# Will this change to a Trainium2 kernel pass its check?

The kernel runs 3 model parts in a row (gemma, jetmoe, whisper) on the 8 cores of one Trainium2 chip. It is written with Tile and Bass and kept as a source tree under src/, which a build step joins into one file. The check builds it, runs it in the instruction-level simulator with the race detector on, and compares the outputs with a reference. The source before the change passes.

## The change

~~~diff
--- a/src/common/exchange.py
+++ b/src/common/exchange.py
@@ -1,10 +1,13 @@
+from concourse import mybir
+from concourse.replica_groups import get_cc_xor_peer_info
+Pool = mybir.EngineType.Pool
 ALL = [list(range(8))]
 SCATTER = "R (S a) d -> S (R a) d"
 GATHER = "R p f -> S p R f"
 GATHER_ROWS = "R (b a) n -> S (R a) (b n)"
 class Round:
-    def __init__(self, cc):
-        self.cc, self.free = cc, list(cc.sems)
+    def __init__(self, tc, cc):
+        self.tc, self.cc, self.free = tc, cc, list(cc.sems)
     def _send(self, out, in_, **pattern):
         sem = self.free.pop(0)
         n = self.cc.remote_dma_broadcast_einops(out, in_, remote_sem=sem, **pattern)
@@ -15,13 +18,25 @@
         return self._send(every, mine, repeat=GATHER)
     def gather_rows(self, every, mine, blocks):
         return self._send(every, mine, repeat=GATHER_ROWS, sizes={"b": blocks})
+    def to_first(self, every, mine):
+        sem = self.free.pop(0)
+        for arm in self.tc.SwitchCoreId([Pool]):
+            rank = arm.logical % 8
+            peers = {r: get_cc_xor_peer_info(arm.logical, rank ^ r, node_id_4=arm.node_id_4) for r in range(8) if r != rank}
+            if rank:
+                to = peers[0]
+                self.cc.remote_dma(
+                    every[:, rank], mine, remote_sem=sem, pid=to.peer_pid, routing_id=to.peer_routing_id, dma_engine_mask=to.peer_dma_mask)
+            else:
+                self.cc.wait_entry_barrier(synchronizes=[every])
+                self.cc.wait_inc(sem, sum(p.peer_dma_mask.bit_count() for p in peers.values()), acquire=[every])
 class Exchange:
     def __init__(self, tc):
         self.tc, self.context = tc, None
     def open(self, outs, sends):
         self.close()
         self.context = self.tc.collective(replica_groups=ALL, shared_outs=[t[:, :] if len(t.shape) == 2 else t[:] for t in outs], sems=sends)
-        self.current = Round(self.context.__enter__())
+        self.current = Round(self.tc, self.context.__enter__())
         return self.current
     def close(self):
         if self.context:
--- a/src/common/kernel.py
+++ b/src/common/kernel.py
@@ -3,6 +3,7 @@
 from src.common.arena import Arena, F32
 from src.common.consts import Consts
 from src.common.exchange import Exchange
+from src.common.order import mm
 from src.common.stream import Stream
 ACT = mybir.ActivationFunctionType
 ALU = mybir.AluOpType
@@ -22,8 +23,8 @@
         return self.arena.place(name, shape, dtype, at)
     def acc(self, shape, dtype=F32, ring=(0, 1, 2, 3)):
         return self.arena.bank(ring, shape, dtype)
-    def stat(self, shape):
-        return self.arena.bank((5,), shape, F32)
+    def fold(self, shape):
+        return self.arena.bank((4, 5), shape, F32)
     def tr(self, shape, dtype=mybir.dt.bfloat16, ring=(6, 7)):
         return self.arena.bank(ring, shape, dtype)
     def evac(self, out, in_):
@@ -36,4 +37,11 @@
         pairs = list(pairs)
         for n, (lhsT, rhs) in enumerate(pairs):
             self.nc.tensor.matmul(out, lhsT, rhs, start=n == 0, stop=n == len(pairs) - 1)
+    def steps(self, out, pairs, columns, every=6):
+        pairs = list(pairs)
+        for n, (lhsT, rhs) in enumerate(pairs):
+            self.nc.tensor.matmul(out, lhsT, rhs, start=n == 0, stop=n == len(pairs) - 1)
+            if n % every == every - 1 and n < len(pairs) - 1:
+                yield mm(every, columns)
+        yield mm((len(pairs) - 1) % every + 1, columns)
 
--- a/src/common/order.py
+++ b/src/common/order.py
@@ -7,13 +7,16 @@
         self.at = inf
 class Timeline:
     def __init__(self):
-        self.now, self.threads, self.stalls = 0.0, [], 0.0
+        self.now, self.threads, self.stalls, self.held = 0.0, [], 0.0, inf
     def spawn(self, stage, rank, delay=0.0):
         self.threads.append([self.now + delay, rank, stage])
     def fire(self, event, delay):
         event.at = self.now + delay
-    @staticmethod
-    def _ready(thread):
+    def hold(self, rank=inf):
+        self.held = rank
+    def _ready(self, thread):
+        if thread[1] >= self.held:
+            return inf
         return thread[0].at if isinstance(thread[0], Event) else thread[0]
     def run(self):
         while self.threads:
--- a/src/common/rows.py
+++ b/src/common/rows.py
@@ -17,29 +17,20 @@
         k.nc.tensor.matmul(
             out[:, 0:w], k.consts.fold_at(ROWS * b, out.shape[0]), recv[:, b * width : b * width + w],
             start=b == 0, stop=b == blocks - 1)
-def summed(k, recv, parts, blocks, width, columns, i):
-    ps = k.arena.bank((4,), [128, width], F32)
-    fold(k, ps[0:parts, :], recv, blocks, width, columns)
-    y = k.place("row_sum", [128, width], F32, at=1536 * (i % 2))
-    k.nc.vector.tensor_copy(y[0:parts, :], ps[0:parts, :])
-    return ps[0:parts, :], y[0:parts, :]
-def totals(k, parts, out, n):
-    p = out.shape[0]
-    ps = k.stat([128, 8])
-    k.nc.tensor.matmul(ps[0:p, 0:n], k.consts.same_row[0:p, 0:p], parts, start=True, stop=True)
-    if n > 1:
-        k.nc.vector.reduce_sum(out, ps[0:p, 0:n], axis=k.X)
-    else:
-        k.nc.vector.tensor_copy(out, ps[0:p, 0:1])
-def residual(k, new, ps, y, old, gain, st, width, eps):
+def totals(k, parts):
+    ps = k.tr([128, 1], F32)
+    p = parts[0].shape[0]
+    k.matmuls(ps[0:p, :], ((k.consts.same_row[0:p, 0:p], one) for one in parts))
+    return ps[0:p, :]
+def residual(k, new, y, old, gain, st, width, eps):
     nc, p = k.nc, new.shape[0]
     junk = k.place("row_junk", [128, y.shape[1]], BF16)
-    nc.scalar.activation(junk[0:p, :], ps, ACT.Square, accum_out=st[0:p, 0:1])
-    yield 0, 1000
-    totals(k, st[0:p, 0:1], st[0:p, 1:2], 1)
-    rstd(nc, st[0:p, 1:2], st[0:p, 1:2], width, eps)
-    nc.vector.scalar_tensor_tensor(y, y, st[0:p, 1:2], gain, ALU.mult, ALU.mult)
-    nc.vector.tensor_tensor(new, y, old, ALU.add)
+    nc.scalar.activation(junk[0:p, :], y, ACT.Square, accum_out=st[0:p, 0:1])
+    yield 0, 700
+    rstd(nc, st[0:p, 1:2], totals(k, [st[0:p, 0:1]]), width, eps)
+    t = k.place("row_sum", [128, y.shape[1]], F32)[0:p, :]
+    nc.vector.scalar_tensor_tensor(t, y, st[0:p, 1:2], gain, ALU.mult, ALU.mult)
+    nc.vector.tensor_tensor(new, t, old, ALU.add)
 def rms(k, h, x, st, cuts, width, eps):
     nc, p = k.nc, x.shape[0]
     junk = k.place("row_junk", [128, x.shape[1]], BF16)
@@ -47,9 +38,8 @@
         nc.vector.memset(st[0:p, 2 : 2 + len(cuts)], 0.0)
     for n, (q, a, b) in enumerate(cuts):
         nc.scalar.activation(junk[0:q, a:b], x[0:q, a:b], ACT.Square, accum_out=st[0:q, 2 + n : 3 + n])
-    yield 100, 3000
-    totals(k, st[0:p, 2 : 2 + len(cuts)], st[0:p, 5:6], len(cuts))
-    rstd(nc, st[0:p, 5:6], st[0:p, 5:6], width, eps)
+    yield 100, 2600
+    rstd(nc, st[0:p, 5:6], totals(k, [st[0:p, 2 + n : 3 + n] for n in range(len(cuts))]), width, eps)
     nc.vector.tensor_scalar(h, x, st[0:p, 5:6], None, ALU.mult)
 def shard(k, out, h, gain, blocks, width):
     nc, p, n = k.nc, h.shape[0], width // 128
--- a/src/common/stream.py
+++ b/src/common/stream.py
@@ -4,9 +4,14 @@
         self.nc, self.arena = nc, arena
         self.base, self.size = arena.spans[span]
         self.cursor = 0
-    def room(self, name, shape, dtype):
+    def restart(self):
+        self.cursor = 0
+    def room(self, name, shape, dtype, fill=False):
         t = self._next(name, shape, dtype)
-        self.nc.vector.memset(t[0:1, 0, 0:1], 0.0)
+        if fill:
+            self.nc.vector.memset(t[:], 0.0)
+        else:
+            self.nc.vector.memset(t[0:1, 0, 0:1], 0.0)
         return t
     def _next(self, name, shape, dtype):
         need = width(dtype)
--- a/src/gemma/ffn.py
+++ b/src/gemma/ffn.py
@@ -35,9 +35,8 @@
         banks = []
         for w in blocks[b]:
             ps = k.acc([128, TOK])
-            k.matmuls(ps[:, 0:n], ((w[:, kt, cut], moving(hT, kt, tiles)) for kt in range(KT)))
+            yield from k.steps(ps[:, 0:n], ((w[:, kt, cut], moving(hT, kt, tiles)) for kt in range(KT)), n)
             banks.append(ps)
-            yield mm(KT, n)
         t = k.place("g_gelu", [128, TOK], F32, at=2048 * (f % 2))
         nc.scalar.activation(t[:, 0:n], banks[0][:, 0:n], ACT.Gelu_apprx_tanh)
         nc.vector.tensor_tensor(hid[:, f, at], t[:, 0:n], banks[1][:, 0:n], ALU.mult)
--- a/src/gemma/front.py
+++ b/src/gemma/front.py
@@ -33,6 +33,9 @@
     nc.vector.memset(rows[:], 0.0)
     for name, at, n in (("gemma_g_a", 0, 18), ("gemma_g_m", 18, 18), ("jetmoe_g_m", 36, 16)):
         nc.scalar.dma_start(out=rows[at : at + n, :], in_=ins[name].rearrange("(k p) -> k p", p=128))
+    return rows
+def columns(k, rows):
+    nc = k.nc
     ps = k.tr([128, 54])
     nc.tensor.transpose(ps[:], rows[0:54, :], k.consts.ident[0:54, 0:54])
     cols = k.place("vec_cols", [128, 54], F32)
--- a/src/gemma/layer.py
+++ b/src/gemma/layer.py
@@ -27,9 +27,11 @@
         self.front.load(3)
         self.front.room()
         self.wo = s.load("g_o", [128, 2, D], BF16, k.ins["gemma_w_o"].rearrange("(k p) d -> p k d", p=128))
-        self.cols = front.gains(k)
+        self.gains = front.gains(k)
         self.tabs = qkv.tables(k, self.front.rs)
         self.mask = attention.mask(k)
+    def prepare(self):
+        self.cols = front.columns(self.k, self.gains)
     def load_ffn(self):
         self.blocks, self.down = ffn.load_hidden(self.k), ffn.load_down(self.k)
     def attend(self, round1):
--- a/src/gemma/stages.py
+++ b/src/gemma/stages.py
@@ -5,7 +5,8 @@
     def __init__(self, k):
         self.k = k
         place = lambda name, dtype, bytes_: [k.place(name, [PARTS, WIDTH], dtype, at=bytes_ * i) for i in range(4)]
-        self.x, self.x1, self.y0 = k.place("g_own", [PARTS, 4, WIDTH], BF16), place("g_x1", F32, 1536), place("g_y0", BF16, 768)
+        self.x, self.y0 = (k.place(n, [PARTS, 4, WIDTH], BF16) for n in ("g_own", "g_y0"))
+        self.x1 = place("g_x1", F32, 1536)
         self.st = [k.place("g_row", [128, 8], F32, at=32 * i) for i in range(8)]
         self.gain = {}
         for n, name in enumerate(("a2", "m2")):
@@ -17,12 +18,14 @@
             rows.spread(k, g, k.ins[f"gemma_g_{name}"], BLOCKS, WIDTH)
             k.nc.vector.tensor_scalar_add(g[0:PARTS, :], g[0:PARTS, :], 1.0)
     def summed(self, i, recv):
-        return rows.summed(self.k, recv, PARTS, BLOCKS, WIDTH, D, i)
+        ps = self.k.fold([128, WIDTH])[0:PARTS, :]
+        rows.fold(self.k, ps, recv, BLOCKS, WIDTH, D)
+        return ps
     def middle(self, i, recv, cols, send):
         k = self.k
         new = self.x1[i][0:PARTS, :]
         y = self.summed(i, recv)
-        yield from rows.residual(k, new, *y, self.x[0:PARTS, i, :], self.gain["a2"][0:PARTS, :], self.st[i], D, EPS)
+        yield from rows.residual(k, new, y, self.x[0:PARTS, i, :], self.gain["a2"][0:PARTS, :], self.st[i], D, EPS)
         h = k.place("g_h", [128, WIDTH], BF16, at=768 * (i % 2))
         yield from rows.rms(k, h[0:PARTS, :], new, self.st[i], [(PARTS, 0, WIDTH)], D, EPS)
         yield 100, 1800
@@ -30,9 +33,7 @@
         rows.shard(k, out[:], h[0:PARTS, :], cols.rearrange("p (b j) -> p j b", b=BLOCKS), BLOCKS, WIDTH)
         send(out[:])
     def last(self, i, recv):
-        k = self.k
-        new = self.x1[i][0:PARTS, :]
         y = self.summed(i, recv)
-        yield from rows.residual(k, new, *y, new, self.gain["m2"][0:PARTS, :], self.st[4 + i], D, EPS)
-        k.nc.vector.tensor_copy(self.y0[i][0:PARTS, :], new)
+        yield from rows.residual(
+            self.k, self.y0[0:PARTS, i, :], y, self.x1[i][0:PARTS, :], self.gain["m2"][0:PARTS, :], self.st[4 + i], D, EPS)
 
--- a/src/jetmoe/gates.py
+++ b/src/jetmoe/gates.py
@@ -18,7 +18,7 @@
         tri = k.place("m_tri", [128, 2, 128], BF16)
         nc.vector.tensor_scalar(tri[:, 0, :], c.ramp[:, 0:128], c.row[:, 0:1], None, ALU.is_ge)
         nc.vector.memset(tri[:, 1, :], 1.0)
-        ps = k.stat([128, 8])
+        ps = k.tr([128, 8], F32)
         nc.tensor.matmul(ps[:, 0:TT], tri[:, 0, :], own[:], start=True, stop=False)
         nc.tensor.matmul(ps[:, 0:TT], tri[:, 1, :], before[:], start=False, stop=True)
         nc.vector.tensor_tensor(pos[:], ps[:, 0:TT], m[:], ALU.mult)
--- a/src/jetmoe/layer.py
+++ b/src/jetmoe/layer.py
@@ -8,29 +8,34 @@
 class JetMoe:
     def __init__(self, k, gemma):
         self.k, self.gemma = k, gemma
-        self.gain = gemma.cols[:, 36:54]
         self.h_all = k.place("m_h_all", [128, TT, 2304], BF16)
         self.send = [k.place("send", [128, D], BF16, at=4608 * (i % 2)) for i in range(TT)]
         self.recv = [k.place("recv", [128, D], BF16, at=4608 * i) for i in range(TT)]
         self.hsT = [k.place(f"m_hsT{m}", [128, 512], BF16) for m in range(2)]
-        self.y1 = [k.place("g_own", [PARTS, WIDTH], BF16, at=768 * i) for i in range(TT)]
+        self.y1 = k.place("g_own", [PARTS, TT, WIDTH], BF16)
         self.ready = [Event() for _ in range(TT)]
         self.finished = [Event() for _ in range(TT)]
         self.shared = [Event() for _ in range(TT)]
+    @property
+    def gain(self):
+        return self.gemma.cols[:, 36:54]
     def load(self):
         k = self.k
         self.w = shared.load(k)
         self.blocks, self.down = experts.load(k)
+        k.stream.restart()
         self.sd = shared.load_down(k)
     def take_over(self, round2):
         k, g = self.k, self.gemma
         def stage(i, landed, recv):
             landed()
+            k.line.hold(8)
             yield from g.rows.last(i, recv)
-            x = g.rows.y0[i][0:PARTS, :]
+            x = g.rows.y0[0:PARTS, i, :]
             h = k.place("g_h", [128, WIDTH], BF16, at=768 * (i % 2))
             yield from rows.rms(k, h[0:PARTS, :], x, g.rows.st[4 + i], CUTS, D, EPS)
             arrived = round2.gather_rows(self.h_all[:, i, :], h[0:PARTS, :], BLOCKS)
+            k.line.hold()
             yield 100, GATHERED
             arrived()
             k.line.fire(self.ready[i], 0)
@@ -41,7 +46,7 @@
             yield self.shared[i - 1]
         yield from shared.tile(self.k, self.h_all, i, self.gain, self.w, self.hsT)
         self.k.line.fire(self.shared[i], 0)
-    def main(self, round3, after, before):
+    def main(self, round3, sent):
         k = self.k
         hgT = k.place("m_hgT", [128, KT, CAP], BF16)
         hid = k.place("m_hidT", [128, FT, CAP], BF16)
@@ -49,22 +54,22 @@
         y = [k.place("m_y", [128, D], BF16, at=4096 * m) for m in range(2)]
         yield self.ready[TT - 1]
         yield from dispatch.taken(k, self.h_all, self.slots, self.gain, hgT)
-        for event in (self.shared[TT - 1], *before):
-            yield event
+        yield self.shared[TT - 1]
         yield from experts.hidden(k, hgT, self.blocks, hid)
         yield from experts.shrink(k, hid, self.down, yT, y)
         exchange = round3()
         for i in range(TT):
             yield from combine.tile(k, i, self.slots, y, self.hsT, self.sd, self.send[i])
             landed = exchange.scatter(self.recv[i][:], self.send[i][:])
-            k.line.spawn(self.finish(i, landed, exchange, after), rank=1 if i == 0 else 6, delay=SCATTERED)
-    def finish(self, i, landed, exchange, after):
+            if i == 0:
+                sent()
+            k.line.spawn(self.finish(i, landed), rank=1 if i == 0 else 6, delay=SCATTERED)
+    def finish(self, i, landed):
         k = self.k
         landed()
-        ps = k.arena.bank((4,), [128, WIDTH], k.float32)
-        rows.fold(k, ps[0:PARTS, :], self.recv[i], BLOCKS, WIDTH, D)
-        k.nc.vector.tensor_tensor(self.y1[i][0:PARTS, :], ps[0:PARTS, :], self.gemma.rows.y0[i][0:PARTS, :], ALU.add)
+        ps = k.fold([128, WIDTH])[0:PARTS, :]
+        rows.fold(k, ps, self.recv[i], BLOCKS, WIDTH, D)
+        k.nc.vector.tensor_tensor(self.y1[0:PARTS, i, :], ps, self.gemma.rows.y0[0:PARTS, i, :], ALU.add)
         yield 800
         k.line.fire(self.finished[i], 0)
-        k.line.spawn(after(exchange, i), rank=9)
 
--- a/src/plan.py
+++ b/src/plan.py
@@ -1,19 +1,19 @@
 from src.common.arena import KB, SBUF_BYTES
 CONSTS = (
     ("c_ramp", 1024), ("c_row", 32), ("c_ident", 256), ("c_ident32", 512), ("c_fold", 480), ("c_fold0", 480), ("c_fold1", 480),
-    ("c_same", 512), ("vec_rows", 256), ("vec_cols", 256), ("w_rows", 256), ("w_cols", 384), ("w_bv", 640), ("w_bias", 2304),
+    ("c_same", 512), ("vec_cols", 256), ("w_cols", 384), ("w_bv", 640), ("w_bias", 2304),
 )
 ROWS = (
-    ("g_own", 3072), ("g_x1", 6144), ("g_y0", 3072), ("g_gain", 1536), ("g_row", 256), ("g_h", 1536), ("g_shard", 1152), ("row_junk", 768), ("row_sum", 3072),
+    ("g_own", 3072), ("g_x1", 6144), ("g_y0", 3072), ("g_gain", 1536), ("g_row", 256), ("g_h", 1536), ("g_shard", 1152), ("row_junk", 768), ("row_sum", 1536),
     ("g_stat", 32),
 )
 SLOTS = (("m_small", 512), ("m_pick", 1280), ("m_back0", 1024), ("m_back1", 1024), ("m_hsT0", 1024), ("m_hsT1", 1024))
 ATTENTION = (
     ("g_qT", 2048), ("g_kT", 2048), ("g_v", 2048), ("g_mixT", 2048), ("cosT", 2048), ("sinT", 2048), ("cos_in", 1024), ("sin_in", 1024),
-    ("g_rot", 4096), ("g_th", 3072), ("g_p", 3072), ("g_pT", 1536), ("g_cs", 1024), ("g_soft", 128), ("c_mask", 1536),
+    ("g_rot", 4096), ("g_th", 3072), ("g_p", 3072), ("g_pT", 1536), ("g_cs", 1024), ("g_soft", 128),
 )
-FFN = (("g_hid", 9216), ("g_gelu", 4096), ("m_tri", 512), ("m_scaled", 1280), ("m_hT", 8192), ("m_hs", 704), ("m_silu", 1408))
-EXPERT = (("m_hgT", 5120), ("m_hidT", 7040), ("m_yT", 5120), ("m_y", 8192), ("m_act", 1280))
+FFN = (("g_hid", 9216), ("g_gelu", 4096), ("gap", 8320), ("m_tri", 512), ("m_scaled", 1280), ("m_hs", 704), ("m_silu", 1408))
+EXPERT = (("m_hgT", 5120), ("m_hidT", 7040), ("m_y", 8192), ("m_act", 1280))
 WHISPER = (
     ("w_x", 1536), ("w_hT", 1920), ("w_qT", 576), ("w_kT", 576), ("w_v", 640), ("w_sc", 1920), ("w_p", 3072), ("w_pT", 2304), ("w_mix", 640),
     ("w_mixT", 576), ("w_part", 2560), ("w_hid", 960), ("w_small", 512), ("w_st", 64), ("w_tail", 192), ("w_mask", 384),
@@ -35,6 +35,10 @@
     )
     for region in regions:
         at = max(stack(s, at, items) for items in region)
+    s["c_mask"] = (s["m_hsT0"][0], 1536)
+    s["vec_rows"], s["w_rows"] = (s["send"][0], 256), (s["send"][0] + 256, 256)
+    s["m_hT"], s["m_yT"] = (s["m_y"][0], 8192), (s["m_hgT"][0], 5120)
+    s["every_y1"] = (s["send"][0], 9216 + 18432)
     s["g_junk"] = (s["g_rot"][0], 4608)
     s["ring"] = (at, (SBUF_BYTES - at) // 64 * 64)
     return s
--- a/src/schedule.py
+++ b/src/schedule.py
@@ -3,17 +3,23 @@
 from src.common.arena import BF16
 from src.common.kernel import Kernel
 from src.common.order import Timeline
+from src.gemma.config import BLOCKS, PARTS, WIDTH
 from src.gemma.layer import Gemma
 from src.jetmoe.gates import Slots
 from src.jetmoe.layer import JetMoe
 from src.plan import sbuf_map
 from src.whisper.layer import SENDS, Whisper
 E = mybir.EngineType
-def store(k, exchange, rows, at, out, natural):
-    landed = exchange.gather_rows(natural[:, :], rows[0:96, :], 6)
-    yield 0, 20000
-    landed()
-    k.nc.sync.dma_start(out=out[at : at + 128, :], in_=natural[:, 0 : out.shape[1]])
+def collected(k, exchange, mine, every, out):
+    columns = out.shape[1]
+    exchange.to_first(every[0:PARTS], mine[0:PARTS])
+    k.nc.gpsimd.tensor_copy(every[0:PARTS, 0], mine[0:PARTS])
+    for b in range(BLOCKS):
+        w = min(WIDTH, columns - b * WIDTH)
+        for i in range(4):
+            rows = out[i * 128 : (i + 1) * 128, b * WIDTH : b * WIDTH + w].rearrange("(r a) n -> a r n", a=16)
+            k.nc.sync.dma_start(out=rows, in_=every[b * 16 : b * 16 + 16, :, i, 0:w])
+    yield 0
 def run(tc, ins, outs):
     with ExitStack() as stack:
         k = Kernel(tc, stack, sbuf_map(), ins, outs)
@@ -28,23 +34,29 @@
         moe = JetMoe(k, gemma)
         moe.load()
         whisper.load()
+        every_y0 = k.stream.room("every_y0", [128, 8, 4, WIDTH], BF16, fill=True)
         rounds = k.exchange
-        natural = [[k.nc.dram_tensor(f"y{n}_{i}", [128, 2304], BF16) for i in range(4)] for n in range(2)]
         def main():
+            yield from whisper.memory.turn()
             whisper.prepare()
             yield from whisper.remember()
+            gemma.prepare()
             yield from gemma.attend(rounds.open([*gemma.recv[0:4], gemma.hT], 8))
             slots.make(k)
             moe.slots = slots
             yield from gemma.inner()
-            second = rounds.open([*gemma.recv[4:8], moe.h_all, *natural[0]], 12)
+            second = rounds.open([*gemma.recv[4:8], moe.h_all], 8)
             yield from gemma.outer(second, moe.take_over(second))
-            for i in range(4):
-                k.line.spawn(store(k, second, gemma.rows.y0[i], i * 128, outs[0], natural[0][i]), rank=4, delay=50000)
-            third = lambda: rounds.open([*moe.recv, *whisper.buffers, *natural[1]], 8 + SENDS)
-            yield from moe.main(third, lambda exchange, i: store(k, exchange, moe.y1[i], i * 128, outs[1], natural[1][i]), [])
+            third = lambda: rounds.open([*moe.recv, whisper.h_all[0], every_y0], 6)
+            yield from moe.main(third, lambda: k.line.spawn(collected(k, rounds.current, gemma.rows.y0, every_y0, outs[0]), rank=4))
             yield moe.finished[0]
-            yield from whisper.main(rounds.current, moe.y1[0])
+            yield from whisper.main(rounds.current, last_round, moe.y1[0:64, 0, :])
+        def last_round():
+            yield moe.finished[3]
+            every_y1 = k.place("every_y1", [128, 8, 4, WIDTH], BF16)
+            k.nc.gpsimd.memset(every_y1[:], 0.0)
+            rounds.open([*whisper.buffers, every_y1], SENDS + 1)
+            yield from collected(k, rounds.current, moe.y1, every_y1, outs[1])
         k.line.spawn(main(), rank=5)
         with tc.manual_schedule(engines={E.PE, E.Pool}):
             k.line.run()
--- a/src/whisper/cross.py
+++ b/src/whisper/cross.py
@@ -20,7 +20,7 @@
     weights = {}
     def scores(h):
         at = slice(64 * (h % 2), 64 * (h % 2) + 64)
-        halves = [k.acc([128, 384]) for _ in range(2)]
+        halves = [k.arena.bank((0, 1, 2, 4), [128, 384], F32) for _ in range(2)]
         for c, ps in enumerate(halves):
             nc.tensor.matmul(ps[0:TOK, :], qT[at, h // 2, :], kT[at, h // 2, c * 384 : c * 384 + 384], start=True, stop=True)
             nc.vector.reduce_max(tmp[0:TOK, h, c : c + 1], ps[0:TOK, :], axis=k.X)
@@ -32,7 +32,7 @@
                 p[0:TOK, c * 384 : c * 384 + 384], ps[0:TOK, :], ACT.Exp, scale=SCALE, bias=tmp[0:TOK, h, 2:3],
                 accum_out=tmp[0:TOK, h, c : c + 1])
         nc.vector.tensor_tensor(st[0:TOK, 1, h : h + 1], tmp[0:TOK, h, 0:1], tmp[0:TOK, h, 1:2], ALU.add)
-    op = k.arena.bank((5,), [128, MINE], F32)
+    op = k.arena.bank((3,), [128, MINE], F32)
     scores(0)
     for h in range(HEADS):
         if h + 1 < HEADS:
--- a/src/whisper/layer.py
+++ b/src/whisper/layer.py
@@ -3,7 +3,7 @@
 from src.common.order import Event
 from src.whisper import cross, ffn, memory, selfattn, steps, vectors
 from src.whisper.config import BLOCKS, CUTS, D, HIDDEN, PARTS, WIDTH
-SCATTERED, GATHERED, SENDS = 5000, 5000, 8
+SCATTERED, GATHERED, SENDS = 5000, 5000, 7
 class Whisper:
     def __init__(self, k):
         self.k = k
@@ -23,7 +23,6 @@
     def prepare(self):
         self.cols = vectors.columns(self.k, *self.raw)
     def remember(self):
-        yield from self.memory.turn()
         yield from self.memory.keys(self.cols)
         yield from self.memory.values()
         self.k.line.fire(self.remembered, 0)
@@ -45,7 +44,7 @@
         ps = steps.summed(k, self.recv[n], columns)
         k.nc.vector.tensor_tensor(new, ps, new, ALU.add)
         yield 1500
-    def main(self, exchange, y1):
+    def main(self, exchange, last_round, y1):
         k, c = self.k, self.cols
         nc = k.nc
         mask = selfattn.mask(k)
@@ -56,6 +55,8 @@
             nc.vector.tensor_copy(xs[0][0:p, a:b], y1[0:p, a:b])
         yield from self.gathered(exchange, 0, xs[0], st[0], c["g_a"], c["b_a"])
         yield from selfattn.attend(k, k.hT, self.w, c, mask)
+        yield from last_round()
+        exchange = k.exchange.current
         part = steps.product(k, selfattn.pairs(k, k.mixT, self.wo), 640)
         yield from self.scattered(exchange, 0, part, 640, xs[0], self.bias["b_o"], xs[1])
         yield from self.gathered(exchange, 1, xs[1], st[1], c["g_c"], c["b_c"])
--- a/src/whisper/steps.py
+++ b/src/whisper/steps.py
@@ -8,7 +8,7 @@
     nc.scalar.activation(junk[0:p, :], x, ACT.Square, accum_out=st[0:p, 0:1])
     nc.vector.reduce_sum(st[0:p, 1:2], x, axis=k.X)
     yield 100, 700
-    ps = k.stat([128, 8])
+    ps = k.tr([128, 2], F32)
     nc.tensor.matmul(ps[0:p, 0:2], k.consts.same_row[0:p, 0:p], st[0:p, 0:2], start=True, stop=True)
     mean, r, square = st[0:p, 4:5], st[0:p, 5:6], st[0:p, 6:7]
     nc.vector.tensor_scalar(mean, ps[0:p, 1:2], 1.0 / D, None, ALU.mult)
@@ -46,7 +46,7 @@
         k.evac(part[0:TOK, c : c + CHUNK], ps[0:TOK, :])
     return part
 def summed(k, recv, columns):
-    out = k.arena.bank((4,), [128, WIDTH], F32)[0:PARTS, :]
+    out = k.fold([128, WIDTH])[0:PARTS, :]
     if columns == D:
         rows.fold(k, out, recv, BLOCKS, WIDTH, D)
         return out
~~~

## Review

The diff adds Stream.restart, which sets cursor to 0, and a fill option on Stream.room; JetMoe.load calls restart between experts.load and shared.load_down. How does src/common/stream.py turn the cursor into an address in the ring, and does anything in it wrap or guard a second use of the same bytes?

~~~text
$ cat -n src/common/stream.py | sed -n '1,60p'
1	from src.common.arena import width
2	class Stream:
3	    def __init__(self, nc, arena, span):
4	        self.nc, self.arena = nc, arena
5	        self.base, self.size = arena.spans[span]
6	        self.cursor = 0
7	    def room(self, name, shape, dtype):
8	        t = self._next(name, shape, dtype)
9	        self.nc.vector.memset(t[0:1, 0, 0:1], 0.0)
10	        return t
11	    def _next(self, name, shape, dtype):
12	        need = width(dtype)
13	        for n in shape[1:]:
14	            need *= n
15	        need = (need + 63) // 64 * 64
16	        if self.cursor + need > self.size:
17	            self.cursor = 0
18	        t = self.arena.raw(name, shape, dtype, self.base + self.cursor)
19	        self.cursor += need
20	        return t
21	    def load(self, name, shape, dtype, *sources):
22	        t = self._next(name, shape, dtype)
23	        for s in sources:
24	            out, in_ = s if isinstance(s, tuple) else (lambda t: t[: shape[0]], s)
25	            self.nc.sync.dma_start(out=out(t), in_=in_)
26	        return t
~~~

The cursor is added to the ring base and wraps to 0 when a tile does not fit; only _next places it, through arena.raw. Restart therefore places the next tile at the ring base, over whatever was streamed there first. In src/schedule.py, which the diff edits, in what order are the streamed loads issued?

~~~text
$ cat -n src/schedule.py | sed -n '1,60p'
1	from contextlib import ExitStack
2	from concourse import mybir
3	from src.common.arena import BF16
4	from src.common.kernel import Kernel
5	from src.common.order import Timeline
6	from src.gemma.layer import Gemma
7	from src.jetmoe.gates import Slots
8	from src.jetmoe.layer import JetMoe
9	from src.plan import sbuf_map
10	from src.whisper.layer import SENDS, Whisper
11	E = mybir.EngineType
12	def store(k, exchange, rows, at, out, natural):
13	    landed = exchange.gather_rows(natural[:, :], rows[0:96, :], 6)
14	    yield 0, 20000
15	    landed()
16	    k.nc.sync.dma_start(out=out[at : at + 128, :], in_=natural[:, 0 : out.shape[1]])
17	def run(tc, ins, outs):
18	    with ExitStack() as stack:
19	        k = Kernel(tc, stack, sbuf_map(), ins, outs)
20	        k.line = Timeline()
21	        gemma, whisper = Gemma(k), Whisper(k)
22	        whisper.load_vectors()
23	        gemma.rows.load()
24	        slots = Slots(k)
25	        whisper.memory.load()
26	        gemma.load()
27	        gemma.load_ffn()
28	        moe = JetMoe(k, gemma)
29	        moe.load()
30	        whisper.load()
31	        rounds = k.exchange
32	        natural = [[k.nc.dram_tensor(f"y{n}_{i}", [128, 2304], BF16) for i in range(4)] for n in range(2)]
33	        def main():
34	            whisper.prepare()
35	            yield from whisper.remember()
36	            yield from gemma.attend(rounds.open([*gemma.recv[0:4], gemma.hT], 8))
37	            slots.make(k)
38	            moe.slots = slots
39	            yield from gemma.inner()
40	            second = rounds.open([*gemma.recv[4:8], moe.h_all, *natural[0]], 12)
41	            yield from gemma.outer(second, moe.take_over(second))
42	            for i in range(4):
43	                k.line.spawn(store(k, second, gemma.rows.y0[i], i * 128, outs[0], natural[0][i]), rank=4, delay=50000)
44	            third = lambda: rounds.open([*moe.recv, *whisper.buffers, *natural[1]], 8 + SENDS)
45	            yield from moe.main(third, lambda exchange, i: store(k, exchange, moe.y1[i], i * 128, outs[1], natural[1][i]), [])
46	            yield moe.finished[0]
47	            yield from whisper.main(rounds.current, moe.y1[0])
48	        k.line.spawn(main(), rank=5)
49	        with tc.manual_schedule(engines={E.PE, E.Pool}):
50	            k.line.run()
51	            rounds.close()
52	        print(f"PE timeline: {k.line.now / 1e3:.0f} us, waiting {k.line.stalls / 1e3:.0f} us")
~~~

The diff to src/plan.py also moves c_mask, vec_rows, w_rows, m_hT and m_yT onto bytes of other spans and adds every_y1 over send and recv. Which regions of sbuf_map follow each other, and where does the ring begin?

~~~text
$ cat -n src/plan.py | sed -n '1,50p'
1	from src.common.arena import KB, SBUF_BYTES
2	CONSTS = (
3	    ("c_ramp", 1024), ("c_row", 32), ("c_ident", 256), ("c_ident32", 512), ("c_fold", 480), ("c_fold0", 480), ("c_fold1", 480),
4	    ("c_same", 512), ("vec_rows", 256), ("vec_cols", 256), ("w_rows", 256), ("w_cols", 384), ("w_bv", 640), ("w_bias", 2304),
5	)
6	ROWS = (
7	    ("g_own", 3072), ("g_x1", 6144), ("g_y0", 3072), ("g_gain", 1536), ("g_row", 256), ("g_h", 1536), ("g_shard", 1152), ("row_junk", 768), ("row_sum", 3072),
8	    ("g_stat", 32),
9	)
10	SLOTS = (("m_small", 512), ("m_pick", 1280), ("m_back0", 1024), ("m_back1", 1024), ("m_hsT0", 1024), ("m_hsT1", 1024))
11	ATTENTION = (
12	    ("g_qT", 2048), ("g_kT", 2048), ("g_v", 2048), ("g_mixT", 2048), ("cosT", 2048), ("sinT", 2048), ("cos_in", 1024), ("sin_in", 1024),
13	    ("g_rot", 4096), ("g_th", 3072), ("g_p", 3072), ("g_pT", 1536), ("g_cs", 1024), ("g_soft", 128), ("c_mask", 1536),
14	)
15	FFN = (("g_hid", 9216), ("g_gelu", 4096), ("m_tri", 512), ("m_scaled", 1280), ("m_hT", 8192), ("m_hs", 704), ("m_silu", 1408))
16	EXPERT = (("m_hgT", 5120), ("m_hidT", 7040), ("m_yT", 5120), ("m_y", 8192), ("m_act", 1280))
17	WHISPER = (
18	    ("w_x", 1536), ("w_hT", 1920), ("w_qT", 576), ("w_kT", 576), ("w_v", 640), ("w_sc", 1920), ("w_p", 3072), ("w_pT", 2304), ("w_mix", 640),
19	    ("w_mixT", 576), ("w_part", 2560), ("w_hid", 960), ("w_small", 512), ("w_st", 64), ("w_tail", 192), ("w_mask", 384),
20	)
21	TRAFFIC = (("w_h", 3 * 3072), ("w_recv", 3 * 2560), ("w_every", 512))
22	def stack(spans, base, items):
23	    for name, size in items:
24	        spans[name] = (base, size)
25	        base += (size + 31) // 32 * 32
26	    return base
27	def sbuf_map():
28	    s = {}
29	    at = 0
30	    for items in (CONSTS, ROWS, SLOTS, (("w_ckT", 4608), ("w_cv", 3840), ("send", 9216), ("recv", 18432))):
31	        at = stack(s, at, items)
32	    regions = (
33	        ((("g_hT", 18432),), (("m_h_all", 18432),), TRAFFIC),
34	        (ATTENTION, FFN, EXPERT, WHISPER, (("c_tmp", 1024), ("c_tmp2", 32), ("g_junk", 4608))),
35	    )
36	    for region in regions:
37	        at = max(stack(s, at, items) for items in region)
38	    s["g_junk"] = (s["g_rot"][0], 4608)
39	    s["ring"] = (at, (SBUF_BYTES - at) // 64 * 64)
40	    return s
~~~

The setup issues whisper.memory, gemma, moe and whisper loads, then the added every_y0 room; the region stack puts the ring after the maximum of the phases. Who else loads or rooms through the stream, and with which shapes?

~~~text
$ grep -rnE 's\.load\(|stream|\.room\(|\.load\(|def load|raw\(' src
src/jetmoe/experts.py:5:def load(k):
src/jetmoe/experts.py:11:            pair.append(k.stream.load(f"m_{name}", [128, KT, BLOCK], BF16, src))
src/jetmoe/experts.py:15:        down.append(k.stream.load("m_down", [128, FT, BLOCK], BF16, src))
src/jetmoe/layer.py:20:    def load(self):
src/jetmoe/layer.py:22:        self.w = shared.load(k)
src/jetmoe/layer.py:23:        self.blocks, self.down = experts.load(k)
src/jetmoe/shared.py:5:def load(k):
src/jetmoe/shared.py:8:    return k.stream.load("s_gu", [128, KT, 2, SHARED], BF16, *w)
src/jetmoe/shared.py:9:def load_down(k):
src/jetmoe/shared.py:10:    return [k.stream.load("s_sd", [n, D], BF16, k.ins["jetmoe_w_sd"][at : at + n, :]) for at, n in SHARED_TILES]
src/whisper/selfattn.py:6:def load(k):
src/whisper/selfattn.py:7:    w = {n: k.stream.load(f"w_{n}", [128, KT, MINE], BF16, k.ins[f"whisper_w_{n}"].rearrange("(k p) f -> p k f", p=128)) for n in "qkv"}
src/whisper/selfattn.py:9:    o = k.stream.load(
src/whisper/cross.py:6:def load(k):
src/whisper/cross.py:7:    q = k.stream.load("w_cq", [128, KT, MINE], BF16, k.ins["whisper_w_cq"].rearrange("(k p) f -> p k f", p=128))
src/whisper/cross.py:9:    o = k.stream.load(
src/whisper/layer.py:16:    def load(self):
src/whisper/layer.py:18:        self.w, self.wo = selfattn.load(k)
src/whisper/layer.py:19:        self.wcq, self.wco = cross.load(k)
src/whisper/layer.py:20:        self.up, self.down = ffn.load(k)
src/whisper/layer.py:21:    def load_vectors(self):
src/whisper/layer.py:22:        self.raw, self.bias = vectors.load(self.k), vectors.over_rows(self.k)
src/whisper/vectors.py:6:def load(k):
src/whisper/memory.py:11:    def load(self):
src/whisper/memory.py:12:        k, s = self.k, self.k.stream
src/whisper/memory.py:13:        self.mem = s.load("mem", [128, RT, D], BF16, k.ins["whisper_mem"].rearrange("(f p) d -> p f d", p=128))
src/whisper/memory.py:14:        self.w = [s.load(f"w_{n}", [128, KT, MINE], BF16, k.ins[f"whisper_w_{n}"].rearrange("(k p) f -> p k f", p=128)) for n in ("ck", "cv")]
src/whisper/memory.py:15:        self.memT = s.room("memT", [128, KT, FRAMES], BF16)
src/whisper/ffn.py:4:def load(k):
src/whisper/ffn.py:5:    up = k.stream.load("w_up", [128, KT, HIDDEN], BF16, k.ins["whisper_w_up"].rearrange("(k p) f -> p k f", p=128))
src/whisper/ffn.py:6:    down = k.stream.load("w_down", [128, FT, D], BF16, k.ins["whisper_w_down"].rearrange("(f p) d -> p f d", p=128))
src/schedule.py:23:        gemma.rows.load()
src/schedule.py:25:        whisper.memory.load()
src/schedule.py:26:        gemma.load()
src/schedule.py:29:        moe.load()
src/schedule.py:30:        whisper.load()
src/gemma/stages.py:13:    def load(self):
src/gemma/layer.py:19:    def load(self):
src/gemma/layer.py:20:        k, s = self.k, self.k.stream
src/gemma/layer.py:21:        w = lambda n: s.load(f"g_{n}", [128, KT, 256], BF16, k.ins[f"gemma_w_{n}"].rearrange("(k p) f -> p k f", p=128))
(61 lines in all)
~~~

_next hands each address to arena.raw. In src/common/arena.py, how do raw, place and bank tell Tile that two names share bytes or a bank?

~~~text
$ cat -n src/common/arena.py | sed -n '1,70p'
1	import concourse.bass as bass
2	from concourse import mybir
3	F32 = mybir.dt.float32
4	BF16 = mybir.dt.bfloat16
5	I32 = mybir.dt.int32
6	KB = 1024
7	SBUF_BYTES = 206 * KB
8	BANK = 2 * KB
9	def width(dtype):
10	    return 2 if dtype == BF16 else 4
11	class Arena:
12	    def __init__(self, tc, stack, spans):
13	        self.tc, self.spans = tc, spans
14	        self.pool = stack.enter_context(tc.tile_pool(name="arena", bufs=1))
15	        self.banks = stack.enter_context(tc.tile_pool(name="banks", bufs=1, space=bass.MemoryType.PSUM))
16	        self.turn = {}
17	        self.count = 0
18	    def place(self, name, shape, dtype, at=0):
19	        offset, size = self.spans[name]
20	        need = width(dtype)
21	        for n in shape[1:]:
22	            need *= n
23	        assert at + need <= size, f"{name}: {at} + {need} > {size}"
24	        assert offset + size <= SBUF_BYTES, f"{name} ends at {offset + size}"
25	        return self.raw(name, shape, dtype, offset + at)
26	    def raw(self, name, shape, dtype, offset):
27	        self.count += 1
28	        full = [128, *shape[1:]]
29	        t = self.pool.tile(full, dtype, name=f"{name}_{self.count}", offset=offset)
30	        return t
31	    def bank(self, ring, shape, dtype=F32):
32	        i = self.turn.get(ring, 0)
33	        self.turn[ring] = i + 1
34	        self.count += 1
35	        return self.banks.tile([128, *shape[1:]], dtype, name=f"ps{self.count}", offset=ring[i % len(ring)] * BANK)
~~~

arena.raw gives every tile an explicit offset in one pool; the grep printed 40 of its 61 lines, cut off at gemma/layer.py:21. The diff puts vec_rows and w_rows in the span send. When does Gemma allocate send, recv and its other tiles, and which streamed tiles does it load or room?

~~~text
$ cat -n src/gemma/layer.py | sed -n '1,80p'
1	from src.common.arena import BF16
2	from src.common.order import Event
3	from src.gemma import attention, ffn, front, qkv, stages
4	from src.gemma.config import BLOCKS, D, FT, KT, TT
5	SCATTERED, GATHERED = 9000, 9000
6	class Gemma:
7	    def __init__(self, k):
8	        self.k = k
9	        self.front, self.rows = front.Front(k), stages.Rows(k)
10	        self.qT, self.kT = (k.place(n, [128, 2, 512], BF16) for n in ("g_qT", "g_kT"))
11	        self.v = k.place("g_v", [128, TT, 256], BF16)
12	        self.mixT = k.place("g_mixT", [128, 2, 512], BF16)
13	        self.hid = k.place("g_hid", [128, FT, 512], BF16)
14	        self.send = [k.place("send", [128, D], BF16, at=4608 * (i % 2)) for i in range(8)]
15	        self.recv = [k.place("recv", [128, D], BF16, at=4608 * (i % 4)) for i in range(8)]
16	        self.hT = k.place("g_hT", [128, TT, 8, 288], BF16)
17	        self.ready = [Event() for _ in range(TT)]
18	        self.done = [Event() for _ in range(TT)]
19	    def load(self):
20	        k, s = self.k, self.k.stream
21	        w = lambda n: s.load(f"g_{n}", [128, KT, 256], BF16, k.ins[f"gemma_w_{n}"].rearrange("(k p) f -> p k f", p=128))
22	        self.front.load(0)
23	        self.wv = w("v")
24	        self.front.load(1)
25	        self.wk, self.wq = w("k"), w("q")
26	        self.front.load(2)
27	        self.front.load(3)
28	        self.front.room()
29	        self.wo = s.load("g_o", [128, 2, D], BF16, k.ins["gemma_w_o"].rearrange("(k p) d -> p k d", p=128))
30	        self.cols = front.gains(k)
31	        self.tabs = qkv.tables(k, self.front.rs)
32	        self.mask = attention.mask(k)
33	    def load_ffn(self):
34	        self.blocks, self.down = ffn.load_hidden(self.k), ffn.load_down(self.k)
35	    def attend(self, round1):
36	        k, f = self.k, self.front
37	        p = {}
38	        def tile(i):
39	            f.stats(i)
40	            yield from f.transpose(i, self.cols)
41	            yield from qkv.values(k, self.wv, f.xT[i // 2], i, self.v)
42	            qkv.table(k, self.tabs, f.rs, i)
43	            yield 500
44	        def group(g):
45	            for w, out in ((self.wk, self.kT), (self.wq, self.qT)):
46	                yield from qkv.rotated(k, w, f.xT[g], self.tabs, g, out)
47	        def rows_out(i):
48	            attention.mix(k, p[i], self.v, f.rs, i, self.mixT)
49	            yield 1000
50	            yield from ffn.to_rows(k, self.mixT, [self.wo[:, 0, :], self.wo[:, 1, :]], i, self.send[i])
51	            landed = round1.scatter(self.recv[i][:], self.send[i][:])
52	            k.line.spawn(self.middle(i, landed, round1), rank=1, delay=SCATTERED)
53	        yield from tile(0)
54	        yield from tile(1)
55	        yield from group(0)
56	        for i in (0, 1):
57	            p[i] = attention.weights(k, self.qT, self.kT, self.mask, i)
58	            yield 300
59	        yield from tile(2)
60	        yield from tile(3)
61	        yield from rows_out(0)
62	        yield from rows_out(1)
63	        yield from group(1)
64	        for i in (2, 3):
65	            p[i] = attention.weights(k, self.qT, self.kT, self.mask, i)
66	            yield 500, 3000 * (i == 3)
67	        yield from rows_out(2)
68	        yield from rows_out(3)
69	    def middle(self, i, landed, round1):
70	        k = self.k
71	        landed()
72	        arrivals = []
73	        send = lambda shard: arrivals.append(round1.gather(self.hT[:, i], shard))
74	        yield from self.rows.middle(i, self.recv[i], self.cols[:, 18:36], send)
75	        yield 300, GATHERED
76	        arrivals[0]()
77	        k.line.fire(self.ready[i], 0)
78	    def inner(self):
79	        args = (self.k, self.hT, self.blocks)
80	        yield self.ready[1]
~~~

Stream._next rounds each per-partition size to 64 bytes. Which numbers do the config files and the loads of experts.py and shared.py give for the streamed shapes and the loops around them, so that the ring offsets after the restart can be summed?

~~~text
$ grep -rnE '^[A-Z_, ]+ = |stream\.(load|room)\(|for (b|f|n|at|c|i|j|src|name|h)\b.* in .*(BLOCK|SHARED|range\((0|F|HID|4|2|5))' src
src/jetmoe/experts.py:7:    for f in range(0, INNER, BLOCK):
src/jetmoe/experts.py:11:            pair.append(k.stream.load(f"m_{name}", [128, KT, BLOCK], BF16, src))
src/jetmoe/experts.py:13:    for n in range(0, D, BLOCK):
src/jetmoe/experts.py:15:        down.append(k.stream.load("m_down", [128, FT, BLOCK], BF16, src))
src/jetmoe/experts.py:19:    for f in range(FT):
src/jetmoe/experts.py:33:        k.matmuls(ps[:], ((down[b][:, f, at * 128 : at * 128 + 128], hid[:, f, :]) for f in range(FT)))
src/jetmoe/experts.py:43:        for j in range(4):
src/jetmoe/config.py:2:D = 2048
src/jetmoe/config.py:3:KT = D // 128
src/jetmoe/config.py:4:TT = 4
src/jetmoe/config.py:5:INNER = 2816
src/jetmoe/config.py:6:FT = INNER // 128
src/jetmoe/config.py:7:SHARED = 176
src/jetmoe/config.py:8:SHARED_TILES = ((0, 128), (128, SHARED - 128))
src/jetmoe/config.py:9:CAP = 160
src/jetmoe/config.py:10:BLOCK = 256
src/jetmoe/config.py:11:SLOT_TILES = ((0, 128), (128, CAP - 128))
src/jetmoe/config.py:12:EPS = 1e-5
src/jetmoe/config.py:13:CUTS = [(PARTS, 0, 128), (PARTS - 16, 128, WIDTH)]
src/jetmoe/config.py:15:SPEC = {
src/jetmoe/layer.py:7:SCATTERED, GATHERED = 9000, 9000
src/jetmoe/shared.py:8:    return k.stream.load("s_gu", [128, KT, 2, SHARED], BF16, *w)
src/jetmoe/shared.py:10:    return [k.stream.load("s_sd", [n, D], BF16, k.ins["jetmoe_w_sd"][at : at + n, :]) for at, n in SHARED_TILES]
src/jetmoe/combine.py:5:    for n in range(0, D, 512):
src/whisper/selfattn.py:5:HIDE = -1e6
src/whisper/selfattn.py:7:    w = {n: k.stream.load(f"w_{n}", [128, KT, MINE], BF16, k.ins[f"whisper_w_{n}"].rearrange("(k p) f -> p k f", p=128)) for n in "qkv"}
src/whisper/selfattn.py:9:    o = k.stream.load(
src/whisper/cross.py:7:    q = k.stream.load("w_cq", [128, KT, MINE], BF16, k.ins["whisper_w_cq"].rearrange("(k p) f -> p k f", p=128))
src/whisper/cross.py:9:    o = k.stream.load(
src/whisper/config.py:1:D = 1280
src/whisper/config.py:2:KT = D // 128
src/whisper/config.py:3:TOK = 96
src/whisper/config.py:4:HEADS = 5
src/whisper/config.py:5:MINE = HEADS * 64
src/whisper/config.py:6:FRAMES = 768
src/whisper/config.py:7:RT = FRAMES // 128
src/whisper/config.py:8:HIDDEN = 640
src/whisper/config.py:9:FT = HIDDEN // 128
src/whisper/config.py:10:EPS = 1e-5
src/whisper/config.py:11:SCALE = 0.125
(109 lines in all)
~~~

The stream grep named src/jetmoe/shared.py:9-10 as load_down, which the diff now loads right after restart. How is the shared-expert down weight cut into tiles, and which shapes and bytes do s_gu and s_sd take?

~~~text
$ cat -n src/jetmoe/shared.py | sed -n '1,60p'
1	from src.common.arena import BF16, F32
2	from src.common.kernel import ACT, ALU
3	from src.common.order import mm
4	from src.jetmoe.config import D, KT, SHARED, SHARED_TILES
5	def load(k):
6	    half = lambda n: lambda t: t[:, :, n, :]
7	    w = [(half(n), k.ins[f"jetmoe_w_{name}"].rearrange("(k p) f -> p k f", p=128)) for n, name in enumerate(("sg", "su"))]
8	    return k.stream.load("s_gu", [128, KT, 2, SHARED], BF16, *w)
9	def load_down(k):
10	    return [k.stream.load("s_sd", [n, D], BF16, k.ins["jetmoe_w_sd"][at : at + n, :]) for at, n in SHARED_TILES]
11	def tile(k, h_all, i, gain, w, hsT):
12	    nc = k.nc
13	    hT = k.place("m_hT", [128, KT, 128], BF16, at=4096 * (i % 2))
14	    for a in range(0, KT, 8):
15	        ps = k.tr([128, 8, 128])
16	        for j in range(8):
17	            nc.tensor.transpose(ps[:, j, :], h_all[:, i, (a + j) * 128 : (a + j + 1) * 128], k.consts.ident[:])
18	        nc.vector.tensor_tensor(hT[:, a : a + 8, :], ps[:], gain[:, a : a + 8].unsqueeze(2).broadcast_to([128, 8, 128]), ALU.mult)
19	        yield mm(8, 128), 600
20	    ps = k.acc([128, 2, SHARED])
21	    k.matmuls(ps[:].rearrange("p n f -> p (n f)"), ((hT[:, kt, :], w[:, kt].rearrange("p n f -> p (n f)")) for kt in range(KT)))
22	    t = k.place("m_silu", [128, SHARED], F32, at=704 * (i % 2))
23	    nc.scalar.activation(t[:], ps[:, 0, :], ACT.Silu)
24	    hs = k.place("m_hs", [128, SHARED], BF16, at=352 * (i % 2))
25	    nc.vector.tensor_tensor(hs[:], t[:], ps[:, 1, :], ALU.mult)
26	    yield mm(KT, 2 * SHARED), 1500
27	    ps = k.tr([128, 2, 128])
28	    for m, (at, n) in enumerate(SHARED_TILES):
29	        nc.tensor.transpose(ps[0:n, m, :], hs[:, at : at + n], k.consts.ident[:])
30	        k.evac(hsT[m][0:n, i * 128 : (i + 1) * 128], ps[0:n, m, :])
31	    yield 150
~~~

shared.py:10 shows two s_sd tiles of D=2048, and gemma/layer.py:14 shows send placed in Gemma's constructor, so vec_rows is allocated after it. The offset of every_y0 now hangs on what whisper.load streams before it. Which shapes do w_co and the other Whisper tiles have, and what do whisper's buffers and h_all take?

~~~text
$ grep -rnE 'BF16, k\.ins|\[[0-9]+, [0-9A-Z]+, D\]|stream\.load|buffers|h_all|last_round|self\.recv|^WIDTH|WIDTH =|PARTS' src/whisper
src/whisper/selfattn.py:7:    w = {n: k.stream.load(f"w_{n}", [128, KT, MINE], BF16, k.ins[f"whisper_w_{n}"].rearrange("(k p) f -> p k f", p=128)) for n in "qkv"}
src/whisper/selfattn.py:9:    o = k.stream.load(
src/whisper/cross.py:7:    q = k.stream.load("w_cq", [128, KT, MINE], BF16, k.ins["whisper_w_cq"].rearrange("(k p) f -> p k f", p=128))
src/whisper/cross.py:9:    o = k.stream.load(
src/whisper/cross.py:10:        "w_co", [128, 3, D], BF16, (lambda t: t[:, 0:2, :], src[0:256, :].rearrange("(m p) d -> p m d", p=128)),
src/whisper/config.py:14:BLOCKS, WIDTH = 4, 384
src/whisper/config.py:15:PARTS = BLOCKS * 16
src/whisper/config.py:16:CUTS = ((PARTS, 0, 128), (PARTS - 16, 128, WIDTH))
src/whisper/layer.py:5:from src.whisper.config import BLOCKS, CUTS, D, HIDDEN, PARTS, WIDTH
src/whisper/layer.py:12:        self.h_all = [k.place("w_h", [128, BLOCKS * WIDTH], BF16, at=3072 * i) for i in range(3)]
src/whisper/layer.py:13:        self.recv = [k.place("w_recv", [128, D], BF16, at=2560 * i) for i in range(3)]
src/whisper/layer.py:15:        self.buffers = [*self.h_all, *self.recv, self.every]
src/whisper/layer.py:32:        h = k.place("g_h", [128, WIDTH], BF16, at=768 * (n % 2))[0:PARTS, :]
src/whisper/layer.py:34:        landed = exchange.gather_rows(self.h_all[n][:], h, BLOCKS)
src/whisper/layer.py:37:        k.hT = steps.turned(k, self.h_all[n], gain, bias)
src/whisper/layer.py:41:        landed = exchange.scatter(self.recv[n][:, 0:columns], part[:])
src/whisper/layer.py:42:        k.nc.gpsimd.tensor_tensor(new, x, bias[0:PARTS, :], ALU.add)
src/whisper/layer.py:45:        ps = steps.summed(k, self.recv[n], columns)
src/whisper/layer.py:52:        xs = [k.place("g_x1", [128, WIDTH], F32, at=1536 * i)[0:PARTS, :] for i in range(4)]
src/whisper/layer.py:70:        y2 = k.place("g_h", [128, WIDTH], BF16)[0:PARTS, :]
src/whisper/layer.py:72:        landed = exchange.gather_rows(self.h_all[0][:], y2, BLOCKS)
src/whisper/layer.py:75:        nc.sync.dma_start(out=k.outs[2][:, :], in_=self.h_all[0][0:96, 0:D])
src/whisper/steps.py:4:from src.whisper.config import BLOCKS, CHUNK, CUTS, D, EPS, KT, PARTS, TILES, TOK, WIDTH
src/whisper/steps.py:6:    nc, p = k.nc, PARTS
src/whisper/steps.py:22:    k.nc.vector.tensor_scalar(h, x, st[0:PARTS, 4:5], st[0:PARTS, 5:6], ALU.subtract, ALU.mult)
src/whisper/steps.py:23:def turned(k, h_all, gain, bias):
src/whisper/steps.py:27:        nc.tensor.transpose(ps[:, kt, :], h_all[0:TOK, kt * 128 : kt * 128 + 128], k.consts.ident[0:TOK, 0:TOK])
src/whisper/steps.py:49:    out = k.arena.bank((4,), [128, WIDTH], F32)[0:PARTS, :]
src/whisper/steps.py:57:            out[:, a:e], k.consts.fold_at(16 * b, PARTS, half), recv[:, at : at + e - a], start=n == 0, stop=n == len(pieces) - 1)
src/whisper/vectors.py:3:from src.whisper.config import BLOCKS, D, HIDDEN, MINE, PARTS, WIDTH
src/whisper/vectors.py:31:        t = out[name] = k.place("w_bias", [PARTS, WIDTH], BF16, at=768 * i)
src/whisper/vectors.py:32:        k.nc.vector.memset(t[0:PARTS, :], 0.0)
src/whisper/memory.py:13:        self.mem = s.load("mem", [128, RT, D], BF16, k.ins["whisper_mem"].rearrange("(f p) d -> p f d", p=128))
src/whisper/memory.py:14:        self.w = [s.load(f"w_{n}", [128, KT, MINE], BF16, k.ins[f"whisper_w_{n}"].rearrange("(k p) f -> p k f", p=128)) for n in ("ck", "cv")]
src/whisper/ffn.py:5:    up = k.stream.load("w_up", [128, KT, HIDDEN], BF16, k.ins["whisper_w_up"].rearrange("(k p) f -> p k f", p=128))
src/whisper/ffn.py:6:    down = k.stream.load("w_down", [128, FT, D], BF16, k.ins["whisper_w_down"].rearrange("(f p) d -> p f d", p=128))
~~~

arena.py:29 passes an explicit offset to pool.tile. Whether a tile that comes later in the ring waits for readers of the earlier tile at the same bytes is decided in Tile. Which docs pages say how tiles at overlapping offsets are opened, released and refused?

~~~text
$ grep -rnE 'offset=|overlap|deadlock|release|same bytes|first (write|access|use)' docs
(library or docs, not printed)
~~~

cross.py:10 gives w_co one tile of shape [128, 3, D] with D=1280, but the shape of w_o under selfattn.py:9 was not shown. Without w_o the bytes after restart sum to 2*4096 + 3*6400 + 6400 + 7680 + 12800 + 12800 = 67072. How many bytes does w_o take, and who reads the q, k and v weights?

~~~text
$ cat -n src/whisper/selfattn.py | sed -n '1,60p'
1	from src.common.arena import BF16, F32
2	from src.common.kernel import ACT, ALU
3	from src.whisper import steps
4	from src.whisper.config import HEADS, KT, MINE, SCALE, TILES, TOK
5	HIDE = -1e6
6	def load(k):
7	    w = {n: k.stream.load(f"w_{n}", [128, KT, MINE], BF16, k.ins[f"whisper_w_{n}"].rearrange("(k p) f -> p k f", p=128)) for n in "qkv"}
8	    src = k.ins["whisper_w_o"]
9	    o = k.stream.load(
10	        "w_o", [128, 3, 640], BF16, (lambda t: t[:, 0:2, :], src[0:256, :].rearrange("(m p) d -> p m d", p=128)),
11	        (lambda t: t[0:64, 2, :], src[256:320, :]))
12	    return w, o
13	def mask(k):
14	    m = k.place("w_mask", [128, TOK], F32)
15	    k.nc.vector.tensor_scalar(m[:], k.consts.ramp[:, 0:TOK], k.consts.row[:, 0:1], HIDE, ALU.is_gt, ALU.mult)
16	    return m
17	def attend(k, hT, w, cols, m):
18	    nc = k.nc
19	    qT = steps.heads_T(k, hT, w["q"], cols["b_q"], "w_qT")
20	    kT = steps.heads_T(k, hT, w["k"], cols["b_k"], "w_kT")
21	    yield 4000
22	    sc = k.place("w_sc", [128, HEADS, TOK], F32)
23	    p = k.place("w_p", [128, HEADS, TOK], BF16)
24	    st = k.place("w_small", [128, 4, 8], F32)
25	    for side in range(2):
26	        ps = k.acc([128, 3, TOK])
27	        at = slice(64 * side, 64 * side + 64)
28	        n = len(range(side, HEADS, 2))
29	        for j in range(n):
30	            nc.tensor.matmul(ps[0:TOK, j, :], qT[at, j, :], kT[at, j, :], start=True, stop=True)
31	        nc.vector.tensor_tensor(sc[0:TOK, side::2, :], ps[0:TOK, 0:n, :], m[0:TOK, :].unsqueeze(1).broadcast_to([TOK, n, TOK]), ALU.add)
32	    vp = k.acc([128, MINE])
33	    k.matmuls(vp[0:TOK, :], ((hT[:, kt, :], w["v"][:, kt, :]) for kt in range(KT)))
34	    v = k.place("w_v", [128, MINE], BF16)
35	    nc.scalar.copy(v[0:TOK, :], vp[0:TOK, :])
36	    yield 3000
37	    nc.vector.reduce_max(st[0:TOK, 0, 0:HEADS], sc[0:TOK], axis=k.X)
38	    nc.vector.tensor_scalar(st[0:TOK, 1, 0:HEADS], st[0:TOK, 0, 0:HEADS], -SCALE, None, ALU.mult)
39	    for h in range(HEADS):
40	        nc.scalar.activation(p[0:TOK, h, :], sc[0:TOK, h, :], ACT.Exp, scale=SCALE, bias=st[0:TOK, 1, h : h + 1], accum_out=st[0:TOK, 2, h : h + 1])
41	    nc.vector.reciprocal(st[0:TOK, 3, 0:HEADS], st[0:TOK, 2, 0:HEADS])
42	    nc.vector.tensor_tensor(p[0:TOK], p[0:TOK], st[0:TOK, 3, 0:HEADS].unsqueeze(2).broadcast_to([TOK, HEADS, TOK]), ALU.mult)
43	    tp = k.tr([128, HEADS, TOK])
44	    for h in range(HEADS):
45	        nc.tensor.transpose(tp[0:TOK, h, :], p[0:TOK, h, :], k.consts.ident[0:TOK, 0:TOK])
46	    pT = k.place("w_pT", [128, HEADS, TOK], BF16)
47	    nc.scalar.copy(pT[0:TOK], tp[0:TOK])
48	    yield 1000
49	    mixT = k.place("w_mixT", [128, 3, TOK], BF16)
50	    for side in range(2):
51	        mx = k.acc([128, 3, TOK])
52	        at = slice(64 * side, 64 * side + 64)
53	        n = len(range(side, HEADS, 2))
54	        for j in range(n):
55	            h = 2 * j + side
56	            nc.tensor.matmul(mx[at, j, :], v[0:TOK, h * 64 : h * 64 + 64], pT[0:TOK, h, :], start=True, stop=True)
57	        nc.vector.tensor_tensor(mixT[at, 0:n, :], mx[at, 0:n, :], cols["b_v"][at, 0:n].unsqueeze(2).broadcast_to([64, n, TOK]), ALU.add)
58	    k.mixT = mixT
59	    yield 500
60	def pairs(k, mixT, w):
~~~

The docs grep pointed to docs/trainium-docs/programming-models/02-tile.md lines 29 and 48, on tiles placed with an offset. Does the first write of a later tile wait for readers of an earlier tile that are issued after that write, and what becomes of an order that closes a cycle?

~~~text
$ cat -n docs/trainium-docs/programming-models/02-tile.md | sed -n '26,70p'
(library or docs, not printed)
~~~

w_o takes 3*640*2 = 3840 bytes, and attend reads q and k at lines 19-20 and v at 33. The Tile page says of tiles placed with an offset that a tile's first write waits for the last use of tiles written earlier on its bytes; it also says that the compile stops where a single instruction has its source in one tile and its destination in a different tile on the same bytes. With every_y0 below the ring end, does the check on the changed kernel pass?

## Verdict

1. The change restarts the ring before s_sd, fills every_y0 after whisper.load, overlays SBUF spans, moves PSUM banks and collects outputs on the first core.
2. Heaviest risk: wrapping every_y0 onto s_sd or w_q, w_k, w_v, whose readers come after round three opens. That would close a cycle. Ring base is 7360+19104+5888+36096+18432+27264 = 114144; its size is 210944-114144 = 96800, rounded down to 96768. From cursor 0: s_sd 2*4096, qkv 3*6400, w_o 3840, w_cq 6400, w_co 7680, w_up 12800, w_down 12800 make 70912. Adding 24576 gives 95488, so nothing wraps (stream.py:16). Tiles from before the restart remain beneath, and Tile orders their last use before the new first write; their readers likely end with shrink.
3. c_mask, vec_rows and w_rows are written during setup; gemma/layer.py:50 passes send[i] to to_rows inside attend, after prepare. m_hT lies under m_y, and main waits for shared[3] before shrink.
4. Semaphores: round two 4+4 = 8; round three 4+1+1 = 6. The last round's seven Whisper sends plus one were not counted in full.
5. Open: a fold bank held across the 700 yield, every_y1's memset before the third round closes, the peer count in to_first, and whether only the first core's outputs are compared. No printed line makes any of these fail; the kernel likely passes.

Forecast: passes.

## The check

~~~text
tile_stack_gemma_jetmoe_whisper.py: 33 modules, 1386 lines
Relative error of output 0 in the simulator: 6.394e-03
Relative error of output 1 in the simulator: 7.468e-03
Relative error of output 2 in the simulator: 9.029e-03
1 passed
~~~

## What the pass rests on

The check passed, with output errors of 6.394e-03, 7.468e-03 and 9.029e-03. The fit of every_y0 from cursor 0 leaves open where the cursor would stand without restart. Which sizes does Gemma's front stream, so that the cursor before k.stream.restart() can be counted?

~~~text
$ grep -rnE '^[A-Z][A-Z_, ]* = |room\(|\.load\(|for .* in range|\], BF16|load_hidden|load_down' src/gemma
src/gemma/stages.py:7:        place = lambda name, dtype, bytes_: [k.place(name, [PARTS, WIDTH], dtype, at=bytes_ * i) for i in range(4)]
src/gemma/stages.py:8:        self.x, self.y0 = (k.place(n, [PARTS, 4, WIDTH], BF16) for n in ("g_own", "g_y0"))
src/gemma/stages.py:10:        self.st = [k.place("g_row", [128, 8], F32, at=32 * i) for i in range(8)]
src/gemma/stages.py:13:            self.gain[name] = k.place("g_gain", [PARTS, WIDTH], BF16, at=768 * n)
src/gemma/stages.py:29:        h = k.place("g_h", [128, WIDTH], BF16, at=768 * (i % 2))
src/gemma/stages.py:32:        out = k.place("g_shard", [128, 288], BF16, at=576 * (i % 2))
src/gemma/config.py:1:D = 2304
src/gemma/config.py:2:KT = D // 128
src/gemma/config.py:3:TOK = 512
src/gemma/config.py:4:TT = TOK // 128
src/gemma/config.py:5:HEAD = 256
src/gemma/config.py:6:HIDDEN = 1152
src/gemma/config.py:7:FT = HIDDEN // 128
src/gemma/config.py:8:EPS = 1e-6
src/gemma/config.py:9:BLOCKS, WIDTH = 6, 384
src/gemma/config.py:10:PARTS = BLOCKS * 16
src/gemma/config.py:11:SPEC = {
src/gemma/layer.py:5:SCATTERED, GATHERED = 9000, 9000
src/gemma/layer.py:10:        self.qT, self.kT = (k.place(n, [128, 2, 512], BF16) for n in ("g_qT", "g_kT"))
src/gemma/layer.py:11:        self.v = k.place("g_v", [128, TT, 256], BF16)
src/gemma/layer.py:12:        self.mixT = k.place("g_mixT", [128, 2, 512], BF16)
src/gemma/layer.py:13:        self.hid = k.place("g_hid", [128, FT, 512], BF16)
src/gemma/layer.py:14:        self.send = [k.place("send", [128, D], BF16, at=4608 * (i % 2)) for i in range(8)]
src/gemma/layer.py:15:        self.recv = [k.place("recv", [128, D], BF16, at=4608 * (i % 4)) for i in range(8)]
src/gemma/layer.py:16:        self.hT = k.place("g_hT", [128, TT, 8, 288], BF16)
src/gemma/layer.py:17:        self.ready = [Event() for _ in range(TT)]
src/gemma/layer.py:18:        self.done = [Event() for _ in range(TT)]
src/gemma/layer.py:21:        w = lambda n: s.load(f"g_{n}", [128, KT, 256], BF16, k.ins[f"gemma_w_{n}"].rearrange("(k p) f -> p k f", p=128))
src/gemma/layer.py:22:        self.front.load(0)
src/gemma/layer.py:24:        self.front.load(1)
src/gemma/layer.py:26:        self.front.load(2)
src/gemma/layer.py:27:        self.front.load(3)
src/gemma/layer.py:28:        self.front.room()
src/gemma/layer.py:29:        self.wo = s.load("g_o", [128, 2, D], BF16, k.ins["gemma_w_o"].rearrange("(k p) d -> p k d", p=128))
src/gemma/layer.py:36:        self.blocks, self.down = ffn.load_hidden(self.k), ffn.load_down(self.k)
src/gemma/layer.py:89:        for i in range(TT):
src/gemma/front.py:13:        self.x.append(self.k.stream.load("x", [128, D], BF16, self.k.ins["gemma_x"][i * 128 : (i + 1) * 128, :]))
src/gemma/front.py:14:    def room(self):
src/gemma/front.py:15:        self.xT = [self.k.stream.room("xT", [128, KT, 256], BF16) for _ in range(2)]
src/gemma/front.py:18:        junk = k.place("g_junk", [128, D], BF16)
(66 lines in all)
~~~

The grep over src named experts.py:5-15 as the last stream loads before the restart, with loops over INNER and D by BLOCK. How many tiles, in which order and of which size does experts.load stream?

~~~text
$ cat -n src/jetmoe/experts.py | sed -n '1,50p'
1	from src.common.arena import BF16, F32
2	from src.common.kernel import ACT, ALU
3	from src.common.order import mm
4	from src.jetmoe.config import BLOCK, CAP, D, FT, INNER, KT, SLOT_TILES
5	def load(k):
6	    blocks, down = [], []
7	    for f in range(0, INNER, BLOCK):
8	        pair = []
9	        for name in ("gate", "up"):
10	            src = k.ins[f"jetmoe_w_{name}"][0].rearrange("(k p) f -> p k f", p=128)[:, :, f : f + BLOCK]
11	            pair.append(k.stream.load(f"m_{name}", [128, KT, BLOCK], BF16, src))
12	        blocks.append(pair)
13	    for n in range(0, D, BLOCK):
14	        src = k.ins["jetmoe_w_down"][0].rearrange("(f p) d -> p f d", p=128)[:, :, n : n + BLOCK]
15	        down.append(k.stream.load("m_down", [128, FT, BLOCK], BF16, src))
16	    return blocks, down
17	def hidden(k, hgT, blocks, hid):
18	    nc = k.nc
19	    for f in range(FT):
20	        b, at = divmod(f, 2)
21	        ps = k.acc([128, 2, CAP])
22	        for n, w in enumerate(blocks[b]):
23	            k.matmuls(ps[:, n, :], ((w[:, kt, at * 128 : at * 128 + 128], hgT[:, kt, :]) for kt in range(KT)))
24	        t = k.place("m_act", [128, CAP], F32, at=640 * (f % 2))
25	        nc.scalar.activation(t[:], ps[:, 0, :], ACT.Silu)
26	        nc.vector.tensor_tensor(hid[:, f, :], t[:], ps[:, 1, :], ALU.mult)
27	        yield mm(2 * KT, CAP)
28	def shrink(k, hid, down, yT, y):
29	    nc = k.nc
30	    for n in range(KT):
31	        b, at = divmod(n, 2)
32	        ps = k.acc([128, CAP])
33	        k.matmuls(ps[:], ((down[b][:, f, at * 128 : at * 128 + 128], hid[:, f, :]) for f in range(FT)))
34	        k.evac(yT[:, n, :], ps[:])
35	        yield mm(FT, CAP)
36	        if n % 4 == 1 and n > 4:
37	            yield from rows(k, yT, y, n - 5)
38	    yield 0, 400
39	    yield from rows(k, yT, y, KT - 4)
40	def rows(k, yT, y, n):
41	    for (at, w), out in zip(SLOT_TILES, y):
42	        ps = k.tr([128, 4, 128])
43	        for j in range(4):
44	            k.nc.tensor.transpose(ps[0:w, j, :], yT[:, n + j, at : at + w], k.consts.ident[:])
45	        k.evac(out[0:w, n * 128 : n * 128 + 512], ps[0:w].rearrange("p j d -> p (j d)"))
46	        yield 250
~~~

In src/gemma/layer.py, load_ffn calls load_hidden and load_down of src/gemma/ffn.py, but no line of their loads is printed yet. How many tiles do they stream, and of which size?

~~~text
$ cat -n src/gemma/ffn.py | sed -n '1,60p'
1	from src.common.arena import BF16, F32
2	from src.common.kernel import ACT, ALU
3	from src.common.order import mm
4	from src.common.rows import moving
5	from src.gemma.config import D, FT, KT, TOK
6	CHUNKS = [(n, min(512, D - n)) for n in range(0, D, 512)]
7	def to_rows(k, innerT, weight, i, send):
8	    for n, w in CHUNKS:
9	        ps = k.acc([128, 512])
10	        k.matmuls(ps[:, 0:w], ((innerT[:, f, i * 128 : (i + 1) * 128], wf[:, n : n + w]) for f, wf in enumerate(weight)))
11	        k.evac(send[:, n : n + w], ps[:, 0:w])
12	        yield mm(len(weight), w)
13	def load_hidden(k):
14	    blocks = []
15	    for b in range(3):
16	        pair = []
17	        for name in ("gate", "up"):
18	            src = k.ins[f"gemma_w_{name}"].rearrange("(k p) f -> p k f", p=128)[:, :, b * 384 : (b + 1) * 384]
19	            pair.append(k.stream.load(f"g_{name}", [128, KT, 384], BF16, src))
20	        blocks.append(pair)
21	    return blocks
22	def load_down(k):
23	    down = []
24	    for f in range(0, FT, 3):
25	        src = k.ins["gemma_w_down"].rearrange("(f p) d -> p f d", p=128)[:, f : f + 3, :]
26	        t = k.stream.load("g_down", [128, 3, D], BF16, src)
27	        down += [t[:, j, :] for j in range(3)]
28	    return down
29	def hidden(k, hT, blocks, fs, tiles, hid):
30	    nc, n = k.nc, 128 * len(tiles)
31	    at = slice(tiles.start * 128, tiles.stop * 128)
32	    for f in fs:
33	        b, j = divmod(f, 3)
34	        cut = slice(j * 128, j * 128 + 128)
35	        banks = []
36	        for w in blocks[b]:
37	            ps = k.acc([128, TOK])
38	            yield from k.steps(ps[:, 0:n], ((w[:, kt, cut], moving(hT, kt, tiles)) for kt in range(KT)), n)
39	            banks.append(ps)
40	        t = k.place("g_gelu", [128, TOK], F32, at=2048 * (f % 2))
41	        nc.scalar.activation(t[:, 0:n], banks[0][:, 0:n], ACT.Gelu_apprx_tanh)
42	        nc.vector.tensor_tensor(hid[:, f, at], t[:, 0:n], banks[1][:, 0:n], ALU.mult)
~~~

experts.py streams 22 tiles of 8192 bytes and 8 of 11264; ffn.py streams nine of 13824. Counted with the wraps, the cursor before restart stands at 67584. Without restart s_sd starts there and every_y0 would span 43520 to 68096. Where does combine.tile, named in jetmoe/layer.py's diff, read sd and write send?

~~~text
$ cat -n src/jetmoe/combine.py | sed -n '1,40p'
1	from src.common.order import mm
2	from src.jetmoe.config import D, SHARED_TILES, SLOT_TILES
3	def tile(k, i, slots, y, hsT, sd, send):
4	    at = slice(i * 128, i * 128 + 128)
5	    for n in range(0, D, 512):
6	        ps = k.acc([128, 512])
7	        pairs = [(hsT[m][0:w, at], sd[m][0:w, n : n + 512]) for m, (_, w) in enumerate(SHARED_TILES)]
8	        pairs += [(slots.back[m][0:w, i, :], y[m][0:w, n : n + 512]) for m, (_, w) in enumerate(SLOT_TILES)]
9	        k.matmuls(ps[:], pairs)
10	        k.evac(send[:, n : n + 512], ps[:])
11	        yield mm(4, 512)
~~~

combine.py:7-9 reads both s_sd tiles for each i and line 10 writes send, whose two buffers repeat from i=2. Without restart, every_y0 would cover bytes 67584 to 68096 of the first s_sd tile. Does the kernel still pass when the one restart line is taken away?

k.stream.restart() keeps every_y0 off bytes of tiles that are read after round three opens. Without it the cursor stands at 67584, the first s_sd tile takes 67584 to 71680, and every_y0 takes 43520 to 68096. The filling memset then waits for combine's last read of s_sd. Combine for i=2 writes send[2] on the bytes of send[0], which waits for the first scatter, and that scatter likely waits for the entry barrier of a round that shares every_y0. The cycle should be a deadlock in Tile's scheduler.

~~~diff
--- a/src/jetmoe/layer.py
+++ b/src/jetmoe/layer.py
@@ -23,7 +23,6 @@
         k = self.k
         self.w = shared.load(k)
         self.blocks, self.down = experts.load(k)
-        k.stream.restart()
         self.sd = shared.load_down(k)
     def take_over(self, round2):
         k, g = self.k, self.gemma
~~~

~~~text
tile_stack_gemma_jetmoe_whisper.py: 33 modules, 1385 lines
E   concourse.bass_interp.DeadlockException: Deadlock detected!
E   Tile w_mask_532_4474 (needed by I-4475, InstTensorScalarPtr from src/whisper/selfattn.py:15) is waiting for a slot of tag 'offset=104928 bytes=384 bufs=1 align_bytes=32' of pool 'arena' (bufs=1); live tiles on the bytes of that tag's free slots: m_y_404_2230.
E   Tile w_st_576_5356 (needed by I-5357, InstMemset from src/whisper/cross.py:18) is waiting for a slot of tag 'offset=104672 bytes=64 bufs=1 align_bytes=32' of pool 'arena' (bufs=1); live tiles on the bytes of that tag's free slots: m_y_404_2230.
E   Tile every_y0_147_401 (needed by I-402, InstMemset from src/common/stream.py:12) is waiting for a slot of tag 'offset=157664 bytes=24576 bufs=1 align_bytes=32' of pool 'arena' (bufs=1); live tiles on the bytes of that tag's free slots: s_sd_137_379.
E   Tile send_97_307 (needed by I-4420, InstTensorCopy from src/common/kernel.py:33) is waiting for a slot of tag 'offset=40800 bytes=4096 bufs=1 align_bytes=32' of pool 'arena' (bufs=1); all of that tag's slots are held by send_95_305.
E   Tile ps527_4440 (needed by I-4441, InstMatmult from src/common/kernel.py:39) is waiting for a slot of tag 'offset=0 bytes=2048 bufs=1 align_bytes=32' of pool 'banks' (bufs=1); all of that tag's slots are held by ps523_4415.
E   If the tiles on a line above must be live at the same time, raise bufs= for their tag or give some of them another tag.
E   If tiles on the same bytes must be live at the same time, give one of them other bytes, for example with offset= or a larger ring window.
Core 0 deadlocked waiting for tile slot w_mask_532_4474 (space=SB, bytes=49152, tag=Some("offset=104928 bytes=384 bufs=1 align_bytes=32_arena_95")) in I-4475
Core 0 deadlocked waiting for tile slot w_st_576_5356 (space=SB, bytes=8192, tag=Some("offset=104672 bytes=64 bufs=1 align_bytes=32_arena_95")) in I-5357
Core 0 deadlocked waiting for tile slot every_y0_147_401 (space=SB, bytes=3145728, tag=Some("offset=157664 bytes=24576 bufs=1 align_bytes=32_arena_95")) in I-402
Core 0 deadlocked waiting for tile slot send_97_307 (space=SB, bytes=524288, tag=Some("offset=40800 bytes=4096 bufs=1 align_bytes=32_arena_95")) in I-4420
Core 0 deadlocked waiting for tile slot send_97_307 (space=SB, bytes=524288, tag=Some("offset=40800 bytes=4096 bufs=1 align_bytes=32_arena_95")) in I-4426
Core 0 deadlocked waiting for tile slot send_97_307 (space=SB, bytes=524288, tag=Some("offset=40800 bytes=4096 bufs=1 align_bytes=32_arena_95")) in I-4432
Core 0 deadlocked waiting for tile slot ps527_4440 (space=PSUM, bytes=262144, tag=Some("offset=0 bytes=2048 bufs=1 align_bytes=32_banks_98")) in I-4441
Core 0 deadlocked waiting for tile slot send_97_307 (space=SB, bytes=524288, tag=Some("offset=40800 bytes=4096 bufs=1 align_bytes=32_arena_95")) in I-4438
(cores stuck: [0]; every core's waits and its program are in check.log)
1 failed
~~~

## Why

In src/jetmoe/layer.py, k.stream.restart() puts the two s_sd tiles at ring bytes 0 to 8192 and, after the Whisper weights, every_y0 at 70912 to 95488; the changed kernel passed. With that line removed, every_y0 spans 43520 to 68096 and the first s_sd tile 67584 to 71680; Tile's scheduler deadlocked at the build, with every_y0's memset waiting for s_sd_137 and send_97 for send_95. combine.tile reads s_sd and writes send for all four tiles after round three, which shares every_y0, opens. The link from the held send through its scatter to round three's entry is inferred, not isolated; the removal moved the Whisper weights too.

In these runs, a receive buffer filled at setup on bytes of a weight that is still to be read after its round opens, for that round's sends, deadlocked; without that overlap the kernel passed.

Read before the verdict: src/common/stream.py:1-60, src/schedule.py:1-60, src/plan.py:1-50, src/common/arena.py:1-70, src/gemma/layer.py:1-80, src/jetmoe/shared.py:1-60, src/whisper/selfattn.py:1-60, docs/trainium-docs/programming-models/02-tile.md:26-70.
